# Will this change to a Trainium2 kernel pass its check?

The kernel runs 3 model parts in a row (w2v, aftf, olmo1) on the 8 cores of one Trainium2 chip. It is written with Tile and Bass and kept as a source tree under src/, which a build step joins into one file. The check builds it, runs it in the instruction-level simulator with the race detector on, and compares the outputs with a reference. The source before the change passes.

## The change

~~~diff
--- a/src/aftf/enter.py
+++ b/src/aftf/enter.py
@@ -6,7 +6,7 @@
     nc, a = K.nc, K.A
     sc = a["stg2"][0:64, 0, :]
     with section(K, "enter_aftf") as s:
-        ready = norms.mean_var(s, nc, sc, norms.stats(s, nc, x, sc))
+        ready = norms.mean_var(s, nc, sc)
         s.dve.wait(norms.rstd(s, nc, sc, EPS, a["power"][0:64, 0:1], ready))
         s.dve.tick(norms.normalize(nc, a["zg2"][:, :], x[:, :], sc))
         s.pool.tick(nc.gpsimd.tensor_tensor(out=a["xC"][:, :], in0=x[:, :], in1=a["bo2"][:, :], op=ALU.add))
--- a/src/aftf/groups.py
+++ b/src/aftf/groups.py
@@ -1,10 +1,10 @@
 from types import SimpleNamespace
 from src.aftf.config import BA, BM, BUP, EPS, GA, GM, MINE
-ENTER = SimpleNamespace(T=MINE, at=0, z="zg2", h="x1_s", vec="vec2", gain=GA, bias=BA, bank=0)
-PROJECT = SimpleNamespace(T=MINE, mix="mix2_d", w="wo2", x="xC", z="zg2", scratch="stg2", row=1, eps=EPS, after="bd2", bank=0)
+ENTER = SimpleNamespace(T=MINE, at=0, z="zg2", h="x1_s", vec="vec2", gain=GA, bias=BA, banks=(4, 5))
+PROJECT = SimpleNamespace(T=MINE, mix="mix2_d", w="wo2", x="xC", z="zg2", scratch="stg2", row=1, eps=EPS, after="bd2")
 def stripe(h):
     return SimpleNamespace(
-        T=32, at=32 * h, z="zg2", h=f"h2_s{h}", vec="vec2", gain=GM, bias=BM, bank=2 * h, hd=f"h2_d{h}", wup="wup2", hid=f"hid2_{h}", bup=BUP,
+        T=32, at=32 * h, z="zg2", h=f"h2_s{h}", vec="vec2", gain=GM, bias=BM, banks=((4, 5), (0, 2))[h], hd=f"h2_d{h}", wup="wup2", hid=f"hid2_{h}", bup=BUP,
         wdn="wdn2", ps=f"p2_{h}_s", pd=f"p2_{h}_d", x="xC", y="y2",
     )
 STRIPES = (stripe(0), stripe(1))
--- a/src/aftf/near.py
+++ b/src/aftf/near.py
@@ -3,26 +3,30 @@
 def columns(r):
     start = (0, 512, 896, 1152)[r]
     return slice(start, start + 512 - 128 * r)
-def run(K):
+def weigh(K):
     nc, a = K.nc, K.A
-    pos, nearT, m = a["pos"], a["nearT"], a["negmax"]
+    pos, m = a["pos"], a["negmax"]
     with section(K, "near") as s:
-        masked, emptied = [], []
         for t in range(4):
-            top = s.dve.tick(nc.vector.tensor_reduce(out=m[:, t : t + 1], in_=pos[:, t, :], axis=AX.X, op=ALU.max, negate=True))
-            s.act.wait(top)
+            s.act.wait(s.dve.tick(nc.vector.tensor_reduce(out=m[:, t : t + 1], in_=pos[:, t, :], axis=AX.X, op=ALU.max, negate=True)))
             ready = s.act.tick(nc.scalar.activation(out=pos[:, t, :], in_=pos[:, t, :], func=ACTF.Exp, bias=m[:, t : t + 1], scale=1.0))
             diag = pos[:, t, 128 * t : 128 * t + 128]
             s.pool.wait(ready)
-            masked.append(s.pool.tick(nc.gpsimd.affine_select(out=diag, in_=diag, pattern=[[-1, 128]], compare_op=ALU.is_ge, fill=0.0, base=0, channel_multiplier=1)))
+            s.pool.tick(nc.gpsimd.affine_select(out=diag, in_=diag, pattern=[[-1, 128]], compare_op=ALU.is_ge, fill=0.0, base=0, channel_multiplier=1))
+        s.last(s.act, m)
+        s.last(s.pool, pos)
+def flip(K):
+    nc, a = K.nc, K.A
+    pos, nearT = a["pos"], a["nearT"]
+    with section(K, "near_flip") as s:
+        emptied = []
         for r in range(4):
-            ps = a.half(4 + r % 2)
-            s.pe.wait(*masked, *emptied[r - 2 : r - 1])
+            ps = a.half(6 + r % 2)
+            s.pe.wait(*emptied[r - 2 : r - 1])
             for t in range(r, 4):
                 step = nc.tensor.transpose(ps[:, 128 * t : 128 * t + 128], pos[:, t, 128 * r : 128 * r + 128], a["ident"][:, :])
             s.dve.wait(s.pe.tick(step))
             emptied.append(s.dve.tick(nc.vector.tensor_copy(nearT[:, columns(r)], ps[:, 128 * r : 512])))
         s.last(s.pe, pos, a["ident"])
-        s.last(s.act, m)
-        s.last(s.dve, nearT, a.pair[2])
+        s.last(s.dve, nearT, a.pair[3])
 
--- a/src/common/consts.py
+++ b/src/common/consts.py
@@ -3,14 +3,16 @@
 PLAN = {
     "ident": (203 * KB, (128, 128), BF16, 0, 17),
     "power": (203 * KB + 256, (128, 8), F32, 0, 17),
+    "warm": (203 * KB + 288, (128, 8), F32, 0, 0),
     "ones": (204 * KB, (1, 512), BF16, 0, 17),
     "ident_f": (64 * KB + 512, (128, 128), F32, 0, 0),
 }
 def make(K):
+    K.nc.gpsimd.memset(K.A["power"][:, :], -0.5)
+    K.nc.scalar.copy(K.A["warm"][:, :], K.A["power"][:, :])
     nc, f, b = K.nc, K.A["ident_f"], K.A["ident"]
     nc.gpsimd.memset(f[:, :], 0.0)
     nc.gpsimd.affine_select(out=f[:, :], in_=f[:, :], pattern=[[-1, 128]], compare_op=ALU.not_equal, fill=1.0, base=0, channel_multiplier=1)
     nc.gpsimd.tensor_copy(b[:, :], f[:, :])
-    nc.gpsimd.memset(K.A["power"][:, :], -0.5)
     nc.gpsimd.memset(K.A["ones"][:, :], 1.0)
 
--- a/src/common/context.py
+++ b/src/common/context.py
@@ -13,9 +13,10 @@
     round: Any = None
     rank: Any = None
     def __post_init__(self):
-        self.rank = self.tc.nc.sync.partition_id()
         self.stream = Stream(self.tc)
         self.sems = [self.tc.alloc_semaphore("steps_" + e) for e in ENGINES]
+    def read_rank(self):
+        self.rank = self.nc.sync.partition_id()
     @property
     def nc(self):
         return self.tc.nc
--- a/src/common/finish.py
+++ b/src/common/finish.py
@@ -1,17 +1,21 @@
 from src.common.section import section
 from src.common.types import ALU
-def run(K, p):
+def run(K, p, stats=None):
     nc, a, T = K.nc, K.A, p.T
     x, y, rows = a[p.x], a[p.y], slice(p.at, p.at + T)
-    with section(K, "finish_" + p.y) as s:
+    with section(K, f"finish_{p.y}{p.at}") as s:
         for half in range(2):
-            ps, cols = a.bank(p.bank + half), slice(512 * half, 512 * half + 512)
+            ps, cols = a.bank(2 * half), slice(512 * half, 512 * half + 512)
             pd = a[f"{p.pd}{half}"]
             for j in range(4):
                 for r in range(8):
                     mm = nc.tensor.matmul(ps[rows, 128 * j : 128 * j + 128], lhsT=pd[:, r, T * j : T * j + T], rhs=a["ident"][:, :], start=r == 0, stop=r == 7)
             s.dve.wait(s.pe.tick(mm))
-            s.dve.tick(nc.vector.tensor_tensor(out=y[rows, cols], in0=x[rows, cols], in1=ps[rows, :], op=ALU.add))
+            done = s.dve.tick(nc.vector.tensor_tensor(out=y[rows, cols], in0=x[rows, cols], in1=ps[rows, :], op=ALU.add))
+            if stats:
+                s.dve.wait(done)
+                s.dve.tick(nc.vector.bn_stats(out=a[stats[0]][rows, stats[1], 2 + 6 * half : 8 + 6 * half], in_=y[rows, cols]))
+                s.last(s.dve, a[stats[0]])
             s.last(s.pe, pd, a["ident"])
-        s.last(s.dve, x, y, a.pair[p.bank // 2])
+        s.last(s.dve, x, y, a.pair[0], a.pair[1])
 
--- a/src/common/norms.py
+++ b/src/common/norms.py
@@ -2,13 +2,14 @@
 def stats(s, nc, x, sc):
     nc.vector.bn_stats(out=sc[:, 2:8], in_=x[:, 0:512])
     return s.dve.tick(nc.vector.bn_stats(out=sc[:, 8:14], in_=x[:, 512:1024]))
-def mean_var(s, nc, sc, ready):
-    s.dve.wait(ready)
+def mean_var(s, nc, sc, *ready):
+    s.dve.wait(*ready)
     return s.dve.tick(nc.vector.bn_aggr(out=sc[:, 0:2], in_=sc[:, 2:14].rearrange("p (a b) -> p a b", a=2)))
 def rstd(s, nc, sc, eps, power, ready):
+    v = sc[:, :, 1] if len(sc.shape) == 3 else sc[:, 1:2]
     s.pool.wait(ready)
-    s.pool.wait(s.pool.tick(nc.gpsimd.tensor_scalar(out=sc[:, 1:2], in0=sc[:, 1:2], scalar1=float(eps), scalar2=None, op0=ALU.add)))
-    return s.pool.tick(nc.gpsimd.tensor_tensor(out=sc[:, 1:2], in0=sc[:, 1:2], in1=power, op=ALU.pow))
+    s.pool.wait(s.pool.tick(nc.gpsimd.tensor_scalar(out=v, in0=v, scalar1=float(eps), scalar2=None, op0=ALU.add)))
+    return s.pool.tick(nc.gpsimd.tensor_tensor(out=v, in0=v, in1=power, op=ALU.pow))
 def shift(s, nc, sc, ready):
     s.pool.wait(ready)
     return s.pool.tick(nc.gpsimd.tensor_scalar(out=sc[:, 14:15], in0=sc[:, 0:1], scalar1=sc[:, 1:2], scalar2=-1.0, op0=ALU.mult, op1=ALU.mult))
--- a/src/common/project.py
+++ b/src/common/project.py
@@ -8,15 +8,15 @@
         for half in range(2):
             for r in range(8):
                 cols = slice(512 * half, 512 * half + 512)
-                mm = nc.tensor.matmul(a.bank(p.bank + half)[0:T, :], lhsT=mix[:, r, :], rhs=w[:, r, cols], start=r == 0, stop=r == 7)
-            s.pe.tick(mm)
-        s.last(s.pe, mix, w, a.pair[p.bank // 2])
+                mm = nc.tensor.matmul(a.bank(2 * half)[0:T, :], lhsT=mix[:, r, :], rhs=w[:, r, cols], start=r == 0, stop=r == 7)
+            s.free(s.pe.tick(mm), a.pair[half])
+        s.last(s.pe, mix, w)
 def norm(K, p):
     nc, a, T = K.nc, K.A, p.T
     x, z, sc = a[p.x], a[p.z], a[p.scratch][0:T, p.row, :]
     with section(K, "norm_" + p.x) as s:
         for half in range(2):
-            ps, cols = a.bank(p.bank + half), slice(512 * half, 512 * half + 512)
+            ps, cols = a.bank(2 * half), slice(512 * half, 512 * half + 512)
             s.dve.wait(s.dve.tick(nc.vector.tensor_tensor(out=x[:, cols], in0=x[:, cols], in1=ps[0:T, :], op=ALU.add)))
             ready = s.dve.tick(nc.vector.bn_stats(out=sc[:, 2 + 6 * half : 8 + 6 * half], in_=x[:, cols]))
         ready = norms.rstd(s, nc, sc, p.eps, a["power"][0:T, 0:1], norms.mean_var(s, nc, sc, ready))
@@ -24,14 +24,14 @@
         ready = s.dve.tick(norms.normalize(nc, z[0:T, :], x[:, :], sc))
         s.pool.wait(ready)
         s.pool.tick(nc.gpsimd.tensor_tensor(out=x[:, :], in0=x[:, :], in1=a[p.after][0:T, :], op=ALU.add))
-        s.last(s.dve, z, a.pair[p.bank // 2])
+        s.last(s.dve, z, a.pair[0], a.pair[1])
         s.last(s.pool, x, a[p.scratch], a["power"], a[p.after])
 def columns(K, p):
     nc, a, T = K.nc, K.A, p.T
     z, h, vec = a[p.z], a[p.h], a[p.vec]
     with section(K, "columns_" + p.h) as s:
         for half, clock in enumerate((s.dve, s.act)):
-            ps = a.half(p.bank + 2 + half)
+            ps = a.half(p.banks[half])
             for k in range(4):
                 x = z[p.at : p.at + T, :].rearrange("p (f k) -> p f k", k=8)[:, :, 4 * half + k]
                 step = nc.tensor.transpose(ps[:, T * k : T * k + T], x, a["ident"][p.at : p.at + T, p.at : p.at + T])
@@ -45,6 +45,6 @@
                 else:
                     step = nc.vector.tensor_scalar(out=out, in0=in_, scalar1=g, scalar2=b, op0=ALU.mult, op1=ALU.add)
             clock.tick(step)
-            s.last(clock, h, vec, a.pair[p.bank // 2 + 1])
+            s.last(clock, h, vec, a.pair[p.banks[half] // 2])
         s.last(s.pe, z, a["ident"])
 
--- a/src/olmo1/enter.py
+++ b/src/olmo1/enter.py
@@ -6,27 +6,31 @@
     nc, a = K.nc, K.A
     sc, z, x = a["stg2"][0:32, 2, :], a["zg2"], y[0:32, :]
     with section(K, "enter_olmo1") as s:
-        ready = norms.mean_var(s, nc, sc, norms.stats(s, nc, x, sc))
+        ready = norms.mean_var(s, nc, sc)
         s.dve.wait(norms.rstd(s, nc, sc, EPS, a["power"][0:32, 0:1], ready))
         s.dve.tick(norms.normalize(nc, z[0:32, :], x, sc))
         s.last(s.dve, y, z, a["stg2"])
         s.last(s.pool, a["power"])
 def columns(K):
     nc, a = K.nc, K.A
-    z, z3, vec, ps = a["zg2"], a["z3_s"], a["vec3"], a.half(2)
+    z, z3, vec = a["zg2"], a["z3_s"], a["vec3"]
+    x = z[0:32, :].rearrange("p (f k) -> p f k", k=8)
     with section(K, "columns_olmo1") as s:
-        for k in range(8):
-            x = z[0:32, :].rearrange("p (f k) -> p f k", k=8)[:, :, k]
-            step = nc.tensor.transpose(ps[:, 32 * k : 32 * k + 32], x, a["ident"][0:32, 0:32])
-        s.dve.wait(s.pe.tick(step))
-        for c in range(16):
-            src = ps[:, 32 * (c % 8) : 32 * (c % 8) + 32]
-            step = nc.vector.tensor_scalar(out=z3[:, c, :], in0=src, scalar1=vec[:, c : c + 1], scalar2=None, op0=ALU.mult)
-        s.dve.tick(step)
+        for half, clock in enumerate((s.dve, s.act)):
+            ps = a.half(4 + half)
+            for k in range(4):
+                step = nc.tensor.transpose(ps[:, 32 * k : 32 * k + 32], x[:, :, 4 * half + k], a["ident"][0:32, 0:32])
+            clock.wait(s.pe.tick(step))
+            for k in range(8):
+                c, src = 8 * (k // 4) + 4 * half + k % 4, ps[:, 32 * (k % 4) : 32 * (k % 4) + 32]
+                if half:
+                    step = nc.scalar.mul(z3[:, c, :], src, vec[:, c : c + 1])
+                else:
+                    step = nc.vector.tensor_scalar(out=z3[:, c, :], in0=src, scalar1=vec[:, c : c + 1], scalar2=None, op0=ALU.mult)
+            s.free(clock.tick(step), z3, a.pair[2], vec)
         for h in range(2):
             step = nc.vector.tensor_copy(a["y2c"][:, 4 * h : 4 * h + 4, :].rearrange("p s n -> p (s n)"), a["y2"][0:32, :])
         s.dve.tick(step)
         s.last(s.pe, z, a["ident"])
-        s.last(s.dve, vec, a["y2"], a["y2c"])
-        s.free((s.dve, 1), z3, a.pair[1])
+        s.last(s.dve, a["y2"], a["y2c"])
 
--- a/src/schedule.py
+++ b/src/schedule.py
@@ -24,17 +24,20 @@
     a, load_ = K.A, K.stream.issue
     A, B, (C, D), P = GROUP["A"], GROUP["B"], aftf_groups.STRIPES, aftf_groups.PROJECT
     load_(K, "first", load.first(K))
-    load.vectors(K)
-    load_(K, "heads", load.heads(K) + aftf_load.positions(K) + load.kept(K))
+    K.read_rank()
+    load.norm_vectors(K)
     consts.make(K)
+    load_(K, "heads", load.entered(K) + load.heads(K) + aftf_load.positions(K) + load.kept(K))
+    load.other_vectors(K)
     with exchange.round_of(K, 6, "h0_1", "mixA_d", "mixB_d", "hA_d", "pA_d0", "pA_d1"):
         load.cast(K, 0, 16)
         w2v_enter.run(K)
         gather(K, "h0_1", "h0_s")
         load.biases(K)
         load.cast(K, 16, 39)
+        near.weigh(K)
         qkv.run(K, 0)
-        near.run(K)
+        near.flip(K)
         load.residual(K)
         qkv.run(K, 1, load.second(K) + aftf_load.early(K))
         aftf_load.vectors(K)
@@ -48,17 +51,17 @@
         project.norm(K, A)
         project.columns(K, A)
         gather(K, "hA_d", "hA_s")
-        attend.steps(K, both, 6)
+        attend.steps(K, both, 4)
         mlp.run(K, A, range(4), loads=olmo1_load.gate_up(K, 0) + olmo1_load.gate_up(K, 1))
         mlp.run(K, A, downs=range(4), beside=both)
+        scatter(K, "pA_d0", "pA_s0")
+        mlp.run(K, A, downs=range(4, 8), beside=both)
+        scatter(K, "pA_d1", "pA_s1")
         scatter(K, "mixB_d", "mixB_s")
-        scatter(K, "pA_d0", "pA_s0")
-        mlp.run(K, A, downs=range(4, 8))
-        scatter(K, "pA_d1", "pA_s1")
         aftf_load.cast(K)
         olmo1_load.cast(K)
     with exchange.round_of(K, 6, "x1_d", "hB_d", "mix2_d", "h2_d0", "h2_d1", "y0_root"):
-        finish.run(K, A)
+        finish.run(K, A, ("stg2", 0))
         enter.run(K, a["yA"])
         project.matmuls(K, B)
         project.columns(K, aftf_groups.ENTER)
@@ -84,7 +87,7 @@
         mlp.run(K, C, downs=range(4, 8))
         scatter(K, "p2_0_d1", "p2_0_s1")
         mlp.run(K, D, range(4))
-        finish.run(K, C)
+        finish.run(K, C, ("stg2", 2))
         olmo1_enter.run(K, a["y2"])
         mlp.run(K, B, downs=(4, 5))
         olmo1_enter.columns(K)
@@ -95,6 +98,7 @@
         for name in ("pB_{}0", "pB_{}1", "p2_1_{}0", "p2_1_{}1"):
             scatter(K, name.format("d"), name.format("s"))
         gateup.quarter(K, 0, olmo1_load.gate_up(K, 2) + olmo1_load.gate_up(K, 3))
+        gateup.quarter(K, 1)
         finish.run(K, B)
         finish.run(K, D)
     with exchange.round_of(K, 9, "y0_root", "y1_root", "res3", "hid3_d0", "hid3_d1", "hid3_d2", "hid3_d3", "y2_root0", "y2_root1"):
@@ -102,12 +106,11 @@
         down.selector(K)
         load_(K, "olmo1_4", olmo1_load.down(K, 2) + olmo1_load.down(K, 3))
         for q in range(4):
-            if q:
+            if q > 1:
                 gateup.quarter(K, q)
             gather(K, f"hid3_d{q}", f"hid3_s{q}")
-            if q == 1:
-                stores.send_stripes(K, a["y0_root"], w2v.B.stripes, a["yB"])
-                stores.send_stripes(K, a["y1_root"], ((0, 1), (256, 1)), a["y2"])
+        stores.send_stripes(K, a["y0_root"], w2v.B.stripes, a["yB"])
+        stores.send_stripes(K, a["y1_root"], ((0, 1), (256, 1)), a["y2"])
         stores.store(K, 0, a["y0_root"])
         stores.store(K, 1, a["y1_root"])
         for i in range(2):
--- a/src/w2v/enter.py
+++ b/src/w2v/enter.py
@@ -5,27 +5,50 @@
 from src.w2v.load import BA, GA
 TILES, ROWS = 5, 80
 def run(K):
-    nc, a = K.nc, K.A
+    nc, a, st = K.nc, K.A, K.A["st1"]
     with section(K, "enter_w2v") as s:
-        seen = [stats(K, s, t) for t in range(2)]
-        rows = norms.stats(s, nc, a["xe1"], a["st1"][0:ROWS, TILES, :])
-        z = [normalize(K, s, t, seen[t]) for t in range(2)]
-        seen.append(stats(K, s, 2))
-        row_columns(K, s, rows, lambda: seen.append(stats(K, s, 3)))
-        seen.append(stats(K, s, 4))
-        z += [normalize(K, s, t, seen[t]) for t in range(2, TILES)]
-        flip(K, s, z)
+        first = std(K, s, 0, 3, [stats(K, s, t) for t in range(3)][-1])
+        more = [stats(K, s, t) for t in (3, 4)][-1]
+        for t in (0, 1, 2):
+            flip(K, s, t, normalize(K, s, t, first))
+        second = std(K, s, 3, 5, more)
+        rows = norms.stats(s, nc, a["xe1"], st[0:ROWS, TILES, :])
+        for t in (3, 4):
+            flip(K, s, t, normalize(K, s, t, second))
+        sc = st[0:ROWS, TILES, :]
+        ready = norms.rstd(s, nc, sc, EPS, a["power"][0:ROWS, 0:1], norms.mean_var(s, nc, sc, rows))
+        full = s.pe.n
+        for k in range(8):
+            empty(K, s, (s.act, s.dve)[k % 2], a["h0_0"][:, k, :], a.half(k)[:, 0:BLOCK], k, (s.pe, full))
+        s.dve.wait(ready)
+        s.pe.wait(s.dve.tick(norms.normalize(nc, a["xe1"][:, :], a["xe1"][:, :], sc)))
+        row_columns(K, s)
         s.last(s.pe, a["ident"], a["xe1"], *(a[f"xt{t}"] for t in range(TILES)))
-        s.last(s.pool, a["st1"], a["power"])
+        s.last(s.pool, st, a["power"])
         for e in (s.act, s.dve):
-            s.last(e, a["h0_0"], a["h0_s"], a["vec1"], a["st1"], a.pair[0], a.pair[1])
+            s.last(e, a["h0_0"], a["h0_s"], a["vec1"], st, *a.pair)
 def stats(K, s, t):
     return norms.stats(s, K.nc, K.A[f"xt{t}"], K.A["st1"][:, t, :])
+def std(K, s, t0, t1, ready):
+    nc, st = K.nc, K.A["st1"]
+    for t in range(t0, t1):
+        ready = norms.mean_var(s, nc, st[:, t, :], ready)
+    ready = norms.rstd(s, nc, st[:, t0:t1, :], EPS, K.A["power"][:, 0 : t1 - t0], ready)
+    odd = t0 + 1 - t0 % 2
+    return norms.shift(s, nc, st[:, odd, :], ready)
 def normalize(K, s, t, ready):
     nc, x, sc = K.nc, K.A[f"xt{t}"][:, :], K.A["st1"][:, t, :]
-    ready = norms.rstd(s, nc, sc, EPS, K.A["power"][:, 0:1], norms.mean_var(s, nc, sc, ready))
-    s.act.wait(norms.shift(s, nc, sc, ready))
+    if t % 2 == 0:
+        s.dve.wait(ready)
+        return s.dve.tick(norms.normalize(nc, x, x, sc))
+    s.act.wait(ready)
     return s.act.tick(nc.scalar.activation(out=x, in_=x, func=ACTF.Identity, bias=sc[:, 14:15], scale=sc[:, 1:2]))
+def flip(K, s, t, ready):
+    nc, x = K.nc, K.A[f"xt{t}"][:, :].rearrange("p (f k) -> p f k", k=8)
+    s.pe.wait(ready)
+    for k in range(8):
+        step = nc.tensor.transpose(K.A.half(k)[:, 128 * t : 128 * t + 128], x[:, :, k], K.A["ident"][:, :])
+    return s.pe.tick(step)
 def empty(K, s, clock, out, in_, k, full):
     nc, vec = K.nc, K.A["vec1"]
     g, b = vec[:, GA + k : GA + k + 1], vec[:, BA + k : BA + k + 1]
@@ -33,29 +56,15 @@
     if clock is s.act:
         return s.act.tick(nc.scalar.activation(out=out, in_=in_, func=ACTF.Identity, bias=b, scale=g))
     return s.dve.tick(nc.vector.tensor_scalar(out=out, in0=in_, scalar1=g, scalar2=b, op0=ALU.mult, op1=ALU.add))
-def row_columns(K, s, ready, between):
-    nc, a, sc = K.nc, K.A, K.A["st1"][0:ROWS, TILES, :]
-    x = a["xe1"]
-    ready = norms.rstd(s, nc, sc, EPS, a["power"][0:ROWS, 0:1], norms.mean_var(s, nc, sc, ready))
-    s.dve.wait(ready)
-    s.pe.wait(s.dve.tick(norms.normalize(nc, x[:, :], x[:, :], sc)))
-    between()
+def row_columns(K, s):
+    nc, a = K.nc, K.A
+    x = a["xe1"][:, :].rearrange("p (f k) -> p f k", k=8)
+    s.pe.wait((s.act, s.act.n), (s.dve, s.dve.n - 1))
     for half, clock in enumerate((s.act, s.dve)):
-        ps = a.half(2 + half)
+        ps = a.half(6 + half)
         for k in range(4):
-            c = x[:, :].rearrange("p (f k) -> p f k", k=8)[:, :, 4 * half + k]
-            step = nc.tensor.transpose(ps[:, ROWS * k : ROWS * k + ROWS], c, a["ident"][0:ROWS, 0:ROWS])
+            step = nc.tensor.transpose(ps[:, ROWS * k : ROWS * k + ROWS], x[:, :, 4 * half + k], a["ident"][0:ROWS, 0:ROWS])
         full = s.pe.tick(step)
         for k in range(4):
             empty(K, s, clock, a["h0_s"][:, 4 * half + k, :], ps[:, ROWS * k : ROWS * k + ROWS], 4 * half + k, full)
-def flip(K, s, z):
-    nc, a, emptied = K.nc, K.A, []
-    s.pe.wait(*z)
-    for k in range(8):
-        ps = a.half(k % 2)[:, 0:BLOCK]
-        s.pe.wait(*emptied[k - 2 : k - 1])
-        for t in range(TILES):
-            x = a[f"xt{t}"][:, :].rearrange("p (f k) -> p f k", k=8)[:, :, k]
-            step = nc.tensor.transpose(ps[:, 128 * t : 128 * t + 128], x, a["ident"][:, :])
-        emptied.append(empty(K, s, (s.act, s.dve)[k % 2], a["h0_0"][:, k, :], ps, k, s.pe.tick(step)))
 
--- a/src/w2v/groups.py
+++ b/src/w2v/groups.py
@@ -1,11 +1,11 @@
 from types import SimpleNamespace
 from src.w2v.config import A, B, EPS
 from src.w2v.load import BM, BUP, GM
-def names(g, bank):
+def names(g, banks):
     n = g.name
     return SimpleNamespace(
         T=g.mine, mix=f"mix{n}_d", w="wo1", x="x" + n, z="zg", h=f"h{n}_s", scratch="stg1", row="AB".index(n), vec="vec1", gain=GM, bias=BM, eps=EPS,
-        after="bd1", bank=bank, hd=f"h{n}_d", wup="wup1", hid="hid" + n, bup=BUP, wdn="wdn1", ps=f"p{n}_s", pd=f"p{n}_d", y="y" + n, at=0,
+        after="bd1", banks=banks, hd=f"h{n}_d", wup="wup1", hid="hid" + n, bup=BUP, wdn="wdn1", ps=f"p{n}_s", pd=f"p{n}_d", y="y" + n, at=0,
     )
-GROUP = {"A": names(A, 0), "B": names(B, 0)}
+GROUP = {"A": names(A, (5, 7)), "B": names(B, (4, 5))}
 
--- a/src/w2v/load.py
+++ b/src/w2v/load.py
@@ -4,10 +4,11 @@
 from src.w2v.config import A, B, rows
 GA, BA, BQ, BK, BV, GM, BM, BUP = 0, 8, 16, 17, 18, 19, 27, 35
 def first(K):
-    x, xe, xt = K.ins["w2v_x"], K.A["xe1"], [K.A[f"xt{t}"] for t in range(5)]
-    tiles = [(xt[t], xt[t][:, :], x[128 * t : 128 * t + 128, :]) for t in range(5)]
-    rest = [(xe, xe[0:64, :], x[bass.ds(K.rank * 64 + 640, 64), :]), (xe, xe[64:80, :], x[bass.ds(K.rank * 16 + 1152, 16), :])]
-    return tiles[:2] + rest + tiles[2:]
+    x, xt = K.ins["w2v_x"], [K.A[f"xt{t}"] for t in range(5)]
+    return [(xt[t], xt[t][:, :], x[128 * t : 128 * t + 128, :]) for t in range(5)]
+def entered(K):
+    x, xe = K.ins["w2v_x"], K.A["xe1"]
+    return [(xe, xe[0:64, :], x[bass.ds(K.rank * 64 + 640, 64), :]), (xe, xe[64:80, :], x[bass.ds(K.rank * 16 + 1152, 16), :])]
 def kept(K):
     out = []
     for g in (A, B):
@@ -19,11 +20,15 @@
     return [folded(K, f"w{n}1", "w2v_w_" + n) for n in "vkq"]
 def second(K):
     return [blocked(K, "wo1", "w2v_w_o"), folded(K, "wup1", "w2v_w_up"), blocked(K, "wdn1", "w2v_w_down")]
-def vectors(K):
+def norm_vectors(K):
+    vectors(K, (("g_a", GA, 8), ("b_a", BA, 8)))
+def other_vectors(K):
     nc, i, s = K.nc, K.ins, K.A["vec1_b"]
-    for name, c, n in (("g_a", GA, 8), ("b_a", BA, 8), ("b_v", BV, 1), ("b_k", BK, 1), ("b_q", BQ, 1), ("g_m", GM, 8), ("b_m", BM, 8)):
-        nc.scalar.dma_start(out=s[:, c : c + n], in_=i["w2v_" + name][:].rearrange("(p k) -> p k", k=n))
+    vectors(K, (("b_v", BV, 1), ("b_k", BK, 1), ("b_q", BQ, 1), ("g_m", GM, 8), ("b_m", BM, 8)))
     nc.scalar.dma_start(out=s[:, BUP : BUP + 4], in_=i["w2v_b_up"][:].rearrange("(j p) -> p j", p=128), allow_slow_non_contiguous=True)
+def vectors(K, names):
+    for name, c, n in names:
+        K.nc.scalar.dma_start(out=K.A["vec1_b"][:, c : c + n], in_=K.ins["w2v_" + name][:].rearrange("(p k) -> p k", k=n))
 def cast(K, c0, c1):
     K.nc.gpsimd.tensor_copy(K.A["vec1"][:, c0:c1], K.A["vec1_b"][:, c0:c1])
 def biases(K):
~~~

## Review

The diff moves PSUM banks, moves sections and reduces attend.steps from 6 to 4 in src/schedule.py. This look reads src/schedule.py to learn the order of the sections around each hunk: what runs between near.weigh and near.flip, and what stands around attend.steps and the scatters?

~~~text
$ cat -n src/schedule.py | sed -n '1,80p'
1	from src.aftf import enter, mix, near
2	from src.aftf import groups as aftf_groups
3	from src.aftf import load as aftf_load
4	from src.aftf import plan as aftf_plan
5	from src.common import arena, consts, exchange, finish, mlp, project, stores
6	from src.common.context import Kernel
7	from src.olmo1 import down, gateup
8	from src.olmo1 import enter as olmo1_enter
9	from src.olmo1 import load as olmo1_load
10	from src.olmo1 import plan as olmo1_plan
11	from src.w2v import attend, load, qkv
12	from src.w2v import enter as w2v_enter
13	from src.w2v import config as w2v
14	from src.w2v import plan as w2v_plan
15	from src.w2v.groups import GROUP
16	PLAN = {**consts.PLAN, **w2v_plan.PLAN, **aftf_plan.PLAN, **olmo1_plan.PLAN}
17	def run(tc, ins, outs):
18	    nc = tc.nc
19	    with nc.sbuf_tensor("arena", [128, arena.SIZE // 4], arena.F32) as slab:
20	        K = Kernel(tc, ins, outs, arena.Arena(nc, slab, PLAN))
21	        with tc.manual_schedule():
22	            stages(K)
23	def stages(K):
24	    a, load_ = K.A, K.stream.issue
25	    A, B, (C, D), P = GROUP["A"], GROUP["B"], aftf_groups.STRIPES, aftf_groups.PROJECT
26	    load_(K, "first", load.first(K))
27	    load.vectors(K)
28	    load_(K, "heads", load.heads(K) + aftf_load.positions(K) + load.kept(K))
29	    consts.make(K)
30	    with exchange.round_of(K, 6, "h0_1", "mixA_d", "mixB_d", "hA_d", "pA_d0", "pA_d1"):
31	        load.cast(K, 0, 16)
32	        w2v_enter.run(K)
33	        gather(K, "h0_1", "h0_s")
34	        load.biases(K)
35	        load.cast(K, 16, 39)
36	        qkv.run(K, 0)
37	        near.run(K)
38	        load.residual(K)
39	        qkv.run(K, 1, load.second(K) + aftf_load.early(K))
40	        aftf_load.vectors(K)
41	        olmo1_load.vectors(K)
42	        aftf_load.biases(K)
43	        both = attend.Attend(K, (w2v.A, w2v.B))
44	        attend.steps(K, both, 12)
45	        scatter(K, "mixA_d", "mixA_s")
46	        attend.steps(K, both, 4)
47	        project.matmuls(K, A)
48	        project.norm(K, A)
49	        project.columns(K, A)
50	        gather(K, "hA_d", "hA_s")
51	        attend.steps(K, both, 6)
52	        mlp.run(K, A, range(4), loads=olmo1_load.gate_up(K, 0) + olmo1_load.gate_up(K, 1))
53	        mlp.run(K, A, downs=range(4), beside=both)
54	        scatter(K, "mixB_d", "mixB_s")
55	        scatter(K, "pA_d0", "pA_s0")
56	        mlp.run(K, A, downs=range(4, 8))
57	        scatter(K, "pA_d1", "pA_s1")
58	        aftf_load.cast(K)
59	        olmo1_load.cast(K)
60	    with exchange.round_of(K, 6, "x1_d", "hB_d", "mix2_d", "h2_d0", "h2_d1", "y0_root"):
61	        finish.run(K, A)
62	        enter.run(K, a["yA"])
63	        project.matmuls(K, B)
64	        project.columns(K, aftf_groups.ENTER)
65	        x1 = gather(K, "x1_d", "x1_s", later=True)
66	        project.norm(K, B)
67	        project.columns(K, B)
68	        x1()
69	        gather(K, "hB_d", "hB_s")
70	        mix.run(K, aftf_load.late(K))
71	        scatter(K, "mix2_d", "mix2_s")
72	        stores.send_stripes(K, a["y0_root"], w2v.A.stripes, a["yA"])
73	        mlp.run(K, B, range(3))
74	        project.matmuls(K, P)
75	        project.norm(K, P)
76	        mlp.run(K, B, (3,))
77	        for p in (C, D):
78	            project.columns(K, p)
79	            gather(K, p.hd, p.h)
80	        mlp.run(K, B, downs=(0, 1, 2, 3))
~~~

src/schedule.py:44-56 showed attend steps at 12, 4 and 6, and mlp.run with beside=both once, before the scatter of mixB_s at line 54; near.run stands between the two qkv runs (lines 36-39). From the changed counts at line 51, this look follows the attend call: how many steps are there, which banks do they use, and what finishes mixB_s?

~~~text
$ cat -n src/w2v/attend.py | sed -n '1,80p'
1	from src.common.section import section
2	from src.common.types import ACTF, ALU, AX
3	from src.w2v.config import BLOCK
4	def units(g, b):
5	    q0, n = g.spans[b]
6	    return [(g, b, e, q0 + 128 * i, 128 * i) for i in range(n // 128) for e in range(2)] + [(g, b, None, q0 + n - 64, n - 64)]
7	def pieces(g, b):
8	    q, end = g.spans[b][0], sum(g.spans[b])
9	    while q < end:
10	        stop = min(end, (q // 256 + 1) * 256)
11	        yield q - g.spans[b][0], q // 256, q % 256 // 32, (stop - q) // 32
12	        q = stop
13	class Attend:
14	    def __init__(self, K, groups):
15	        self.K, self.s, self.i = K, None, 0
16	        self.todo = [u for g in groups for b in range(2) for u in units(g, b)]
17	        self.exps, self.scaled, self.flipped, self.copied, self.mixed = [], [], [], [], []
18	    def into(self, s, flips):
19	        assert len(self.flipped) == len(self.copied) or self.flipped[-1][1] in flips, "transposes wait in a bank that is given up"
20	        self.s, self.flips = s, flips
21	    def ends(self, i):
22	        return 0 <= i < len(self.todo) and (i + 1 == len(self.todo) or self.todo[i + 1][:2] != self.todo[i][:2])
23	    def step(self):
24	        K, s, i, n = self.K, self.s, self.i, len(self.todo)
25	        if 0 <= i - 4 < n:
26	            self.copied.append(copy(K, s, self.todo[i - 4], i - 4, *self.flipped[i - 4]))
27	        if i < n:
28	            self.exps.append(weigh(K, s, self.todo[i], i, self.exps[-2:-1], [m for m, _ in self.flipped[i - 4 : i - 3]]))
29	        if 0 <= i - 3 < n:
30	            n_free = len(self.flips) - 1
31	            bank = self.flips[(i - 3) % len(self.flips)]
32	            self.flipped.append(flip(K, s, i - 3, bank, self.scaled[i - 3], self.copied[-1 - n_free : -n_free or None]))
33	        if 0 <= i - 1 < n:
34	            self.scaled.append(scale(K, s, i - 1, self.exps[i - 1]))
35	        if self.ends(i - 4):
36	            self.mixed.append(mix(K, s, *self.todo[i - 4][:2], self.copied[-2:], self.mixed[-1:]))
37	        self.i += 1
38	def weigh(K, s, unit, i, pair_free, p_free):
39	    nc, a = K.nc, K.A
40	    g, b, e, q0, _ = unit
41	    q, kT, pair, p, att = a["q" + g.name], a["kT"], a.pair[i % 2], a[f"p{i % 4}"], a["att1"]
42	    st = att[:, i, :]
43	    s.pe.wait(*pair_free)
44	    for half in range(2):
45	        c = BLOCK * b + 320 * half
46	        for e1 in (0, 1) if e is None else (e,):
47	            rows = slice(64 * e1, 64 * e1 + 64)
48	            out, cols = (pair[rows, half, 0:320], slice(q0, q0 + 64)) if e is None else (pair[:, half, 0:320], slice(q0, q0 + 128))
49	            step = nc.tensor.matmul(out, lhsT=q[rows, cols], rhs=kT[rows, c : c + 320], start=True, stop=True)
50	    s.dve.wait(s.pe.tick(step))
51	    top = s.dve.tick(nc.vector.tensor_reduce(out=st[:, 0:1], in_=pair[:, :, 0:320], axis=AX.XY, op=ALU.max, negate=True))
52	    s.act.wait(top, *p_free)
53	    out = p[:, :].rearrange("p (h c) -> p h c", h=2)
54	    s.last(s.pe, q, kT)
55	    s.last(s.act, pair, att, p)
56	    return s.act.tick(nc.scalar.activation(out=out, in_=pair[:, :, 0:320], func=ACTF.Exp, bias=st[:, 0:1], scale=1.0, accum_out=st[:, 1:2]))
57	def scale(K, s, i, ready):
58	    nc, p, att = K.nc, K.A[f"p{i % 4}"], K.A["att1"]
59	    st = att[:, i, :]
60	    s.dve.wait(ready)
61	    s.dve.wait(s.dve.tick(nc.vector.reciprocal(st[:, 2:3], st[:, 1:2])))
62	    s.last(s.dve, p, att)
63	    return s.dve.tick(nc.vector.tensor_scalar(out=p[:, :], in0=p[:, :], scalar1=st[:, 2:3], scalar2=None, op0=ALU.mult))
64	def flip(K, s, i, bank, ready, bank_free):
65	    nc, p, ps = K.nc, K.A[f"p{i % 4}"], K.A.half(bank)
66	    s.pe.wait(ready, *bank_free)
67	    for r in range(5):
68	        step = nc.tensor.transpose(ps[:, 128 * r : 128 * r + 128], p[:, 128 * r : 128 * r + 128], K.A["ident"][:, :])
69	    s.last(s.pe, p, K.A["ident"], K.A.pair[bank // 2])
70	    return s.pe.tick(step), bank
71	def copy(K, s, unit, i, ready, bank):
72	    nc, a = K.nc, K.A
73	    _, b, e, _, c = unit
74	    cols = a.half(bank)[:, 0:640].rearrange("p (r t) -> p r t", r=5)
75	    clock, put = (s.dve, nc.vector.tensor_copy) if i % 4 == 3 else (s.act, nc.scalar.copy)
76	    clock.wait(ready)
77	    for e1 in (0, 1) if e is None else (e,):
78	        pT, n = a[f"pT{2 * b + e1}"], 64 if e is None else 128
79	        step = put(pT[:, :, c : c + n], cols[:, :, 64 * e1 : 64 * e1 + 64] if e is None else cols)
80	        s.last(clock, pT, a.pair[bank // 2])
~~~

Attend.step (src/w2v/attend.py:23-37) lags by one, three and four steps, weigh alternates a.pair[0] and a.pair[1], and flip takes the bank from self.flips, whose list was not shown. This look reads on in the same file: which banks do steps and beside use, and how is the end of the mixing checked?

~~~text
$ cat -n src/w2v/attend.py | sed -n '80,130p'
80	        s.last(clock, pT, a.pair[bank // 2])
81	    return clock.tick(step)
82	def mix(K, s, g, b, ready, bank_free):
83	    nc, a, n = K.nc, K.A, g.spans[b][1]
84	    out, mixed = a.bank(5)[:, 0:n], a[f"mix{g.name}_s"]
85	    s.pe.wait(*ready, *bank_free)
86	    for r in range(5):
87	        for e in range(2):
88	            rows, pT = slice(64 * e, 64 * e + 64), a[f"pT{2 * b + e}"]
89	            step = nc.tensor.matmul(out[rows, :], lhsT=a["v"][:, 5 * b + r, rows], rhs=pT[:, r, 0:n], start=r == 0, stop=r == 4)
90	            s.last(s.pe, pT, a["v"])
91	    s.dve.wait(s.pe.tick(step))
92	    for c, h, s0, ns in pieces(g, b):
93	        step = nc.vector.tensor_copy(mixed[:, s0 : s0 + ns, 32 * h : 32 * h + 32], out[:, c : c + 32 * ns].rearrange("p (s i) -> p s i", i=32))
94	    s.last(s.dve, mixed, a.pair[2])
95	    return s.dve.tick(step)
96	def steps(K, attend, n):
97	    with section(K, f"attend{attend.i}") as s:
98	        attend.into(s, (4, 6))
99	        for _ in range(n):
100	            attend.step()
~~~

The step function's user mlp.run takes beside=both in the diff at src/schedule.py; this look asks which lines of the tree name beside, spans, banks and step calls, so that the number of steps can be counted?

~~~text
$ grep -rnE 'beside|spans|\.step\(|\.into\(|KB = |banks|\.bank\(|\.half\(|\.pair' src
src/olmo1/down.py:10:    sel, res, y, out = a["sel"], a["res3"], a[f"y3_{i}"], a.bank(4 + 2 * i)[:, 0:256]
src/olmo1/down.py:22:        s.last(s.dve, y, a.pair[2 + i])
src/olmo1/gateup.py:9:            ps, sg = a.pair[(2 * q + j) % 4], a[f"sg{j}"]
src/olmo1/gateup.py:22:            s.free(done, a.pair[(2 * q + j) % 4], sg)
src/olmo1/plan.py:2:KB = 1024
src/olmo1/enter.py:16:    z, z3, vec, ps = a["zg2"], a["z3_s"], a["vec3"], a.half(2)
src/olmo1/enter.py:31:        s.free((s.dve, 1), z3, a.pair[1])
src/schedule.py:53:        mlp.run(K, A, downs=range(4), beside=both)
src/common/arena.py:22:        self.pair = [nc.alloc_psum_tensor(f"pair{i}", [128, 2, 512], F32) for i in range(PAIRS)]
src/common/arena.py:26:        return self.pair[i // 2][:, i % 2, :]
src/common/arena.py:28:        return self.pair[i // 2][:, i % 2, :].bitcast(BF16)
src/common/mlp.py:12:        return self.K.A.bank(6 + (self.i - 1) % 2)[:, 0:n]
src/common/mlp.py:16:def up(K, s, p, banks, tiles):
src/common/mlp.py:21:            ps = banks.take(nr * T)
src/common/mlp.py:28:            s.last(s.act, hid, a[p.vec], a.pair[3])
src/common/mlp.py:29:            banks.give(s.act.tick(nc.scalar.activation(out=out, in_=ps, func=ACTF.Gelu_apprx_tanh, bias=b)))
src/common/mlp.py:31:def down(K, s, p, banks, tiles):
src/common/mlp.py:34:    s.pe.wait(*banks.emptied[-1:])
src/common/mlp.py:37:            ps = banks.take(nr * T)
src/common/mlp.py:40:            e, copy = ((s.dve, nc.vector.tensor_copy), (s.act, nc.scalar.copy))[banks.i % 2]
src/common/mlp.py:44:            s.last(e, out, a.pair[3])
src/common/mlp.py:45:            banks.give(e.tick(copy(out[:, r0 : r0 + nr, T * (j % 4) : T * (j % 4) + T], ps.rearrange("p (s t) -> p s t", t=T))))
src/common/mlp.py:47:def run(K, p, ups=(), downs=(), beside=None, loads=()):
src/common/mlp.py:50:        banks = Banks(K, s)
src/common/mlp.py:51:        if beside:
src/common/mlp.py:52:            beside.into(s, (4,))
src/common/mlp.py:53:        for other, steps in ((None, up(K, s, p, banks, ups)), (beside, down(K, s, p, banks, downs))):
src/common/mlp.py:55:                if banks.i == 1:
src/common/mlp.py:58:                    other.step()
src/common/project.py:11:                mm = nc.tensor.matmul(a.bank(p.bank + half)[0:T, :], lhsT=mix[:, r, :], rhs=w[:, r, cols], start=r == 0, stop=r == 7)
src/common/project.py:13:        s.last(s.pe, mix, w, a.pair[p.bank // 2])
src/common/project.py:19:            ps, cols = a.bank(p.bank + half), slice(512 * half, 512 * half + 512)
src/common/project.py:27:        s.last(s.dve, z, a.pair[p.bank // 2])
src/common/project.py:34:            ps = a.half(p.bank + 2 + half)
src/common/project.py:48:            s.last(clock, h, vec, a.pair[p.bank // 2 + 1])
src/common/consts.py:2:KB = 1024
src/common/finish.py:8:            ps, cols = a.bank(p.bank + half), slice(512 * half, 512 * half + 512)
src/common/finish.py:16:        s.last(s.dve, x, y, a.pair[p.bank // 2])
src/aftf/mix.py:8:    ps = a.bank(bank)
src/aftf/mix.py:25:        step = nc.tensor.matmul(K.A.bank(bank)[:, 128 * r : 512], lhsT=src[:, r, :], rhs=K.A["nearT"][:, columns(r)], start=r == 0, stop=r == 3, skip_group_check=True)
(74 lines in all)
~~~

The read before showed flips (4, 6) in src/w2v/attend.py:98 and mix on bank 5 at line 84, and the grep one bank (4,) in src/common/mlp.py:52; whether the attention ends in mlp.run stays open until mlp.py and w2v/config.py are read. The sections in the diff place waits between engines: how do s.last, s.free and the tick counts order one section after another?

~~~text
$ cat -n src/common/section.py | sed -n '1,80p'
1	from contextlib import contextmanager
2	ENGINES = ("tensor", "scalar", "vector", "gpsimd")
3	def whole(t):
4	    return t[tuple(slice(None) for _ in t.shape)]
5	class Clock:
6	    def __init__(self, section, engine, sem):
7	        self.section, self.engine, self.sem, self.n, self.seen = section, engine, sem, 0, {}
8	    def tick(self, step):
9	        step.then_inc(self.sem, 1)
10	        self.n += 1
11	        return self, self.n
12	    def wait(self, *marks):
13	        for clock, n in marks:
14	            if clock.section is self.section and self.seen.get(clock, 0) < n:
15	                self.seen[clock] = n
16	                self.engine.wait_ge(clock.sem, n)
17	class Section:
18	    def __init__(self, nc, sems, done):
19	        self.done, self.at_end, self.loads = done, {}, {}
20	        self.sp = Clock(self, nc.sync, None)
21	        self.clocks = [Clock(self, getattr(nc, e), sem) for e, sem in zip(ENGINES, sems)]
22	        self.pe, self.act, self.dve, self.pool = self.clocks
23	    def free(self, mark, *tensors):
24	        self.done.setdefault((mark[0].sem, mark[1]), []).extend(map(whole, tensors))
25	    def last(self, clock, *tensors):
26	        for t in tensors:
27	            self.at_end[clock, t.name] = t
28	    def close(self):
29	        for (clock, _), t in self.at_end.items():
30	            self.free((clock, clock.n), t)
31	        for c in self.clocks:
32	            if c.n:
33	                self.done.setdefault((c.sem, c.n), [])
34	@contextmanager
35	def section(K, name):
36	    done = {}
37	    with K.nc.named_scope(name), K.tc.tile_critical(name=name, done=done):
38	        s = Section(K.nc, K.sems, done)
39	        yield s
40	        s.close()
~~~

From the diff, attend.steps drops from 6 to 4 and the downs in mlp.run now carry beside=both twice. This look opens src/common/mlp.py: how many attend steps does one call of mlp.run make, and what asserts or drains remain at its end?

~~~text
$ cat -n src/common/mlp.py | sed -n '1,70p'
1	from src.common.section import section
2	from src.common.types import ACTF
3	def chunks(T):
4	    n = 8 if 8 * T <= 512 else 4
5	    return [(r, n) for r in range(0, 8, n)]
6	class Banks:
7	    def __init__(self, K, s):
8	        self.K, self.s, self.i, self.emptied = K, s, 0, []
9	    def take(self, n):
10	        self.s.pe.wait(*self.emptied[-2:-1] if self.i > 1 else ())
11	        self.i += 1
12	        return self.K.A.bank(6 + (self.i - 1) % 2)[:, 0:n]
13	    def give(self, mark):
14	        self.emptied.append(mark)
15	        return mark
16	def up(K, s, p, banks, tiles):
17	    nc, a, T = K.nc, K.A, p.T
18	    h, w, hid = a[p.hd], a[p.wup], a[p.hid]
19	    for j in tiles:
20	        for r0, nr in chunks(T):
21	            ps = banks.take(nr * T)
22	            for k in range(8):
23	                cols = h[:, r0 : r0 + nr, T * k : T * k + T]
24	                mm = nc.tensor.matmul(ps, lhsT=w[:, k, 128 * j : 128 * j + 128], rhs=cols, start=k == 0, stop=k == 7)
25	            s.act.wait(s.pe.tick(mm))
26	            b, out = a[p.vec][:, p.bup + j : p.bup + j + 1], hid[:, j, r0 * T : r0 * T + nr * T]
27	            s.last(s.pe, h, w)
28	            s.last(s.act, hid, a[p.vec], a.pair[3])
29	            banks.give(s.act.tick(nc.scalar.activation(out=out, in_=ps, func=ACTF.Gelu_apprx_tanh, bias=b)))
30	            yield
31	def down(K, s, p, banks, tiles):
32	    nc, a, T = K.nc, K.A, p.T
33	    w, hid = a[p.wdn], a[p.hid]
34	    s.pe.wait(*banks.emptied[-1:])
35	    for j in tiles:
36	        for r0, nr in chunks(T):
37	            ps = banks.take(nr * T)
38	            for k in range(4):
39	                mm = nc.tensor.matmul(ps, lhsT=w[:, k, 128 * j : 128 * j + 128], rhs=hid[:, k, r0 * T : r0 * T + nr * T], start=k == 0, stop=k == 3)
40	            e, copy = ((s.dve, nc.vector.tensor_copy), (s.act, nc.scalar.copy))[banks.i % 2]
41	            e.wait(s.pe.tick(mm))
42	            out = a[f"{p.ps}{j // 4}"]
43	            s.last(s.pe, w, hid)
44	            s.last(e, out, a.pair[3])
45	            banks.give(e.tick(copy(out[:, r0 : r0 + nr, T * (j % 4) : T * (j % 4) + T], ps.rearrange("p (s t) -> p s t", t=T))))
46	            yield
47	def run(K, p, ups=(), downs=(), beside=None, loads=()):
48	    a = K.A
49	    with section(K, f"mlp_{p.hid}_{len(ups)}{len(downs)}") as s:
50	        banks = Banks(K, s)
51	        if beside:
52	            beside.into(s, (4,))
53	        for other, steps in ((None, up(K, s, p, banks, ups)), (beside, down(K, s, p, banks, downs))):
54	            for _ in steps:
55	                if banks.i == 1:
56	                    K.stream.put(K, s, loads, (s.pe, 1))
57	                if other:
58	                    other.step()
~~~

The unit list is built from g.spans in src/w2v/attend.py:4-6 and 16. This look asks in src/w2v/config.py which spans there are, in order to count units.

~~~text
$ grep -rnE . src/w2v/config.py
1:from dataclasses import dataclass
2:from concourse import bass
3:D, HEADS, HD, HID = 1024, 16, 64, 4096
4:BLOCK, BLOCKS, TOKENS = 640, 2, 1280
5:EPS = 1e-5
6:@dataclass(frozen=True)
7:class Group:
8:    name: str
9:    stripes: tuple
10:    spans: tuple
11:    @property
12:    def tokens(self):
13:        return 256 * len(self.stripes)
14:    @property
15:    def mine(self):
16:        return 32 * len(self.stripes)
17:A = Group("A", ((1, 2), (513, 2)), ((0, 320), (320, 192)))
18:B = Group("B", ((0, 2), (512, 2), (1024, 1)), ((0, 320), (320, 448)))
19:def rows(ap, first, step, start, n):
20:    if step == 1:
21:        return ap[bass.ds(start + first, n), :]
22:    return ap.rearrange("(n two) d -> n two d", two=2)[bass.ds(start + first // 2, n), first % 2, :]
~~~

Spans of 320 and 192, then 320 and 448, give 5+3+5+7 = 20 units, and A has one chunk per down (8*64 = 512), so four downs make four steps: 12+4+4+4 = 24 reach the last mix at i-4 = 19. Open hazards: reordered exchanges, tile lifetimes, bank releases, cross-section order. How does exchange.py count the moved scatters and sends?

~~~text
$ cat -n src/common/exchange.py | sed -n '1,80p'
1	from contextlib import contextmanager
2	from concourse import mybir
3	from concourse.replica_groups import get_cc_xor_peer_info
4	from src.common.section import whole
5	from src.common.types import CORES, GROUPS
6	@contextmanager
7	def round_of(K, transfers, *filled):
8	    outs = [whole(K.A[n]) for n in filled]
9	    with K.tc.collective(replica_groups=GROUPS, shared_outs=outs, sems=transfers) as cc:
10	        K.round = (cc, iter(cc.sems))
11	        yield
12	        assert next(K.round[1], None) is None, "the round has transfers left"
13	def send(K, dst, src, later, **how):
14	    cc, sems = K.round
15	    arrived = next(sems)
16	    with K.nc.named_scope("send_" + src.tensor.name):
17	        inc = cc.remote_dma_broadcast_einops(dst, src, remote_sem=arrived, **how)
18	        if later:
19	            return lambda: cc.wait_inc(arrived, inc, acquire=[dst], block_collective=True)
20	        cc.wait_inc(arrived, inc, acquire=[dst])
21	def gather(K, dst, src, later=False):
22	    flat = src if len(src.shape) == 2 else src.rearrange("p k t -> p (k t)")
23	    return send(K, dst, flat, later, repeat="R p c -> S p R c")
24	def scatter(K, dst, src, later=False):
25	    return send(K, dst, src, later, rearrange="R p S c -> S p R c")
26	def to_root(K, dst, parts):
27	    cc, sems = K.round
28	    arrived = next(sems)
29	    for place, src in parts(0):
30	        K.nc.gpsimd.dma_start(out=place, in_=src)
31	    for arm in K.tc.SwitchCoreId([mybir.EngineType.Pool], n=128):
32	        rank = arm.logical % CORES
33	        if rank:
34	            peer = get_cc_xor_peer_info(arm.logical, rank)
35	            for place, src in parts(rank):
36	                cc.remote_dma(place, src, remote_sem=arrived, pid=peer.peer_pid, routing_id=peer.peer_routing_id, dma_engine_mask=peer.peer_dma_mask)
37	        else:
38	            masks = [get_cc_xor_peer_info(arm.logical + r, r).peer_dma_mask for r in range(1, CORES)]
39	            cc.wait_entry_barrier(synchronizes=[whole(dst)])
40	            cc.wait_inc(arrived, len(parts(0)) * sum(m.bit_count() for m in masks), acquire=[whole(dst)])
~~~

src/common/exchange.py:14-28 showed that each transfer takes the next semaphore of its round, so order alone fixes it, and the changed order keeps six transfers; no count is shared. Quarter 1, xe1 and stg2 are now used at other times, and warm is a new tile. Where do the plans in src place tiles by KB offset, and which tiles share those bytes?

~~~text
$ grep -rnE '^ +"?.*(hid3_s|sg\{?|sg0|stg2|xe1|xt|pos"|negmax|nearT|st1|h0_|KB|base|yA|yB|y2)' src/olmo1/plan.py
6:    **{f"gate{i}": (GATE_AT[i] * KB, (128, 2, 8, 256), BF16, (2, 2, 12, 15)[i], 16) for i in range(4)},
7:    **{f"upw{i}": (GATE_AT[i] * KB + 8 * KB, (128, 2, 8, 256), BF16, (2, 2, 12, 15)[i], 16) for i in range(4)},
8:    **{f"dn{i}": (DOWN_AT[i] * KB, (128, 8, 2, 256), BF16, (13, 13, 14, 14)[i], 17) for i in range(4)},
9:    "z3_s": (67 * KB, (128, 16, 32), BF16, 15, 16),
10:    "z3_d": (135 * KB, (128, 8, 512), BF16, 11, 16),
11:    "sel": (44 * KB, (32, 224), BF16, 14, 17),
12:    "sel_f": (45 * KB, (32, 224), F32, 14, 14),
13:    "res3": (20 * KB, (32, 8, 256), BF16, 16, 17),
14:    **{f"hid3_s{q}": ((62 + q) * KB, (128, 2, 256), BF16, 16, 17) for q in range(4)},
15:    **{f"hid3_d{q}": ((102 + 8 * q) * KB, (128, 8, 512), BF16, 16, 17) for q in range(4)},
16:    "sg0": (193 * KB, (128, 256), F32, 16, 16),
17:    "sg1": (194 * KB, (128, 256), F32, 16, 16),
18:    **{f"y3_{i}": (66 * KB + 512 * i, (128, 256), BF16, 17, 17) for i in range(2)},
19:    "y2c": (16 * KB, (32, 8, 256), BF16, 15, 17),
20:    "vec3": (197 * KB + 320, (128, 16), F32, 0, 15),
21:    "vec3_b": (197 * KB + 384, (128, 16), BF16, 0, 5),
~~~

src/olmo1/plan.py:14 and 16-17 place hid3_s1 at 63 KB in stages 16 to 17 and sg0, sg1 at 193 and 194 KB in stage 16; the other plans were not shown. Since quarter 1 now writes before finish of B and D, this look follows the arena: are overlapping tiles ordered by the library, and is xe1 or stg2 read after another tile takes its bytes?

~~~text
$ cat -n src/common/arena.py | sed -n '1,50p'
1	from src.common.types import BF16, F32
2	SIZE = 207 * 1024
3	PAIRS = 4
4	def width(shape, dtype):
5	    n = 4 if dtype == F32 else 2
6	    for d in shape[1:]:
7	        n *= d
8	    return n
9	def check(plan):
10	    rows = [(o, o + width(s, t), a, b, n) for n, (o, s, t, a, b) in plan.items()]
11	    for i, (lo, hi, a, b, n) in enumerate(rows):
12	        assert hi <= SIZE and lo % 32 == 0, f"{n} ends at {hi}"
13	        for lo2, hi2, a2, b2, n2 in rows[:i]:
14	            assert hi <= lo2 or hi2 <= lo or b < a2 or b2 < a, f"{n} and {n2} share bytes in stages {max(a, a2)}..{min(b, b2)}"
15	class Arena:
16	    def __init__(self, nc, slab, plan):
17	        check(plan)
18	        base = nc.lookup_mloc(slab).addr
19	        self.t = {n: nc.alloc_sbuf_tensor_at(n, list(s), t, offset=base + o) for n, (o, s, t, _, _) in plan.items()}
20	        for name, shape in (("y0_root", [1280, 1024]), ("y1_root", [512, 1024]), ("y2_root0", [128, 2048]), ("y2_root1", [128, 2048])):
21	            self.t[name] = nc.dram_tensor(name, shape, BF16)
22	        self.pair = [nc.alloc_psum_tensor(f"pair{i}", [128, 2, 512], F32) for i in range(PAIRS)]
23	    def __getitem__(self, name):
24	        return self.t[name]
25	    def bank(self, i):
26	        return self.pair[i // 2][:, i % 2, :]
27	    def half(self, i):
28	        return self.pair[i // 2][:, i % 2, :].bitcast(BF16)
~~~

src/common/arena.py:9-14 goes by the stage ranges written in the plans, so a use moved outside its range is not refused by that check. With four steps, scale(19) and its read of att1 (src/w2v/attend.py:57-63) now fall in the downs, after the gate loads. Where and until which stage do att1, p3, mixB_s, xe1 and pos lie?

~~~text
$ cat -n src/w2v/plan.py | sed -n '1,60p'
1	from src.common.types import BF16, F32
2	KB = 1024
3	PLAN = {
4	    **{f"xt{t}": ((46 + 2 * t) * KB, (128, 1024), BF16, 0, 0) for t in range(5)},
5	    "xe1": (56 * KB, (80, 1024), BF16, 0, 0),
6	    "h0_s": (58 * KB, (128, 8, 80), BF16, 0, 1),
7	    "h0_0": (0, (128, 8, 640), BF16, 0, 1),
8	    "h0_1": (10 * KB, (128, 8, 640), BF16, 0, 1),
9	    "wq1": (121 * KB, (128, 8, 128), BF16, 0, 1),
10	    "wk1": (123 * KB, (128, 8, 128), BF16, 0, 1),
11	    "wv1": (125 * KB, (128, 8, 128), BF16, 0, 1),
12	    "vT": (190 * KB, (128, 640), BF16, 1, 1),
13	    "qA": (135 * KB, (128, 512), BF16, 1, 6),
14	    "qB": (136 * KB, (128, 768), BF16, 1, 6),
15	    "kT": (137 * KB + 512, (128, 1280), BF16, 1, 6),
16	    "v": (140 * KB, (128, 10, 128), BF16, 1, 6),
17	    "p0": (142 * KB + 512, (128, 640), BF16, 2, 6),
18	    "p1": (142 * KB + 1792, (128, 640), BF16, 2, 6),
19	    "p2": (142 * KB + 3072, (128, 640), BF16, 2, 6),
20	    "p3": (142 * KB + 4352, (128, 640), BF16, 2, 6),
21	    **{f"pT{i}": ((181 * KB, 147 * KB + 512)[i // 2] + 4480 * (i % 2), (128, 5, 448), BF16, 2, 6) for i in range(4)},
22	    "wo1": (70 * KB, (128, 8, 1024), BF16, 0, 7),
23	    "wup1": (86 * KB, (128, 8, 512), BF16, 0, 9),
24	    "wdn1": (94 * KB, (128, 4, 1024), BF16, 0, 11),
25	    "xA": (102 * KB, (64, 1024), F32, 0, 8),
26	    "xB": (106 * KB, (96, 1024), F32, 0, 13),
27	    "xAb": (110 * KB, (64, 1024), BF16, 0, 1),
28	    "xBb": (112 * KB, (96, 1024), BF16, 0, 1),
29	    "mixA_s": (114 * KB, (128, 8, 64), BF16, 2, 4),
30	    "mixA_d": (115 * KB, (128, 8, 64), BF16, 0, 4),
31	    "mixB_s": (116 * KB, (128, 8, 96), BF16, 3, 7),
32	    "mixB_d": (117 * KB + 512, (128, 8, 96), BF16, 0, 7),
33	    "hA_s": (121 * KB, (128, 8, 64), BF16, 4, 6),
34	    "hB_s": (122 * KB, (128, 8, 96), BF16, 7, 9),
35	    "hA_d": (127 * KB, (128, 8, 512), BF16, 0, 6),
36	    "hB_d": (143 * KB, (128, 8, 768), BF16, 7, 9),
37	    "hidA": (159 * KB, (128, 4, 512), BF16, 6, 6),
38	    "hidB": (159 * KB, (128, 4, 768), BF16, 9, 11),
39	    **{f"pA_s{h}": (165 * KB + 4096 * h, (128, 8, 256), BF16, 6, 8) for h in range(2)},
40	    **{f"pA_d{h}": (173 * KB + 4096 * h, (128, 8, 256), BF16, 0, 8) for h in range(2)},
41	    **{f"pB_s{h}": (181 * KB + 6144 * h, (128, 8, 384), BF16, 11, 13) for h in range(2)},
42	    **{f"pB_d{h}": (143 * KB + 6144 * h, (128, 8, 384), BF16, 11, 13) for h in range(2)},
43	    "yA": (193 * KB, (64, 1024), BF16, 8, 10),
44	    "yB": (195 * KB, (96, 1024), BF16, 13, 14),
45	    "vec1_b": (199 * KB, (128, 40), BF16, 0, 1),
46	    "vec1": (197 * KB, (128, 40), F32, 0, 13),
47	    "bo1": (66 * KB, (96, 1024), BF16, 0, 1),
48	    "bd1": (68 * KB, (96, 1024), BF16, 0, 13),
49	    "st1": (62 * KB + 512, (128, 6, 16), F32, 0, 1),
50	    "stg1": (197 * KB + 768, (128, 2, 16), F32, 4, 13),
51	    "att1": (63 * KB, (128, 20, 4), F32, 2, 6),
52	    "zg": (64 * KB, (96, 1024), BF16, 4, 7),
53	}
~~~

src/w2v/plan.py:13-20 and 51 keep att1, p0 to p3 and qA to kT through stage 6, to which hidA belongs, so the later scale stays inside its lifetime; xB, pB_d0 and yB lie clear of hid3_s1 at 63 KB and of sg0 and sg1. From plan imports at src/schedule.py:4, where do pos, negmax, nearT, stg2, y2, xC and p2_1_d lie?

~~~text
$ cat -n src/aftf/plan.py | sed -n '1,60p'
1	from src.common.types import BF16, F32
2	KB = 1024
3	PLAN = {
4	    "pos": (42 * KB, (128, 4, 512), BF16, 0, 9),
5	    "nearT": (156 * KB + 256, (128, 1280), BF16, 0, 10),
6	    "wq2": (22 * KB, (128, 8, 128), BF16, 0, 10),
7	    "wk2": (24 * KB, (128, 8, 128), BF16, 0, 10),
8	    "wv2": (20 * KB, (128, 8, 128), BF16, 0, 10),
9	    "wup2": (26 * KB, (128, 8, 512), BF16, 0, 14),
10	    "wdn2": (34 * KB, (128, 4, 1024), BF16, 0, 14),
11	    "wo2": (70 * KB, (128, 8, 1024), BF16, 8, 12),
12	    "x1_s": (123 * KB + 512, (128, 8, 64), BF16, 8, 10),
13	    "x1_d": (135 * KB, (128, 8, 512), BF16, 7, 10),
14	    "heT": (62 * KB, (128, 512), BF16, 10, 10),
15	    "hvT": (63 * KB, (128, 512), BF16, 10, 10),
16	    "sig": (64 * KB, (128, 512), BF16, 10, 10),
17	    "heN": (65 * KB, (128, 4, 128), BF16, 10, 10),
18	    "hvN": (66 * KB, (128, 4, 128), BF16, 10, 10),
19	    "rden": (114 * KB, (128, 512), F32, 10, 10),
20	    "mix2_s": (119 * KB, (128, 8, 64), BF16, 10, 12),
21	    "mix2_d": (120 * KB, (128, 8, 64), BF16, 10, 12),
22	    "xC": (110 * KB, (64, 1024), F32, 8, 15),
23	    "zg2": (205 * KB, (64, 1024), BF16, 8, 15),
24	    **{f"h2_s{h}": (124 * KB + 512 + 512 * h, (128, 8, 32), BF16, 12, 14) for h in range(2)},
25	    **{f"h2_d{h}": ((127 + 4 * h) * KB, (128, 8, 256), BF16, 10, 14) for h in range(2)},
26	    **{f"hid2_{h}": ((155 + 2 * h) * KB, (128, 4, 256), BF16, 14, 14) for h in range(2)},
27	    **{f"p2_{h}_s{j}": ((165 + 4 * h + 2 * j) * KB, (128, 8, 128), BF16, 14, 15) for h in range(2) for j in range(2)},
28	    **{f"p2_{h}_d{j}": ((173 + 4 * h + 2 * j) * KB, (128, 8, 128), BF16, 10, 15) for h in range(2) for j in range(2)},
29	    "y2": (42 * KB, (64, 1024), BF16, 15, 17),
30	    "bo2": (199 * KB, (64, 1024), BF16, 5, 8),
31	    "bd2": (201 * KB, (64, 1024), BF16, 5, 15),
32	    "vec2": (197 * KB + 160, (128, 40), F32, 0, 15),
33	    "vec2_b": (198 * KB, (128, 40), BF16, 0, 7),
34	    "stg2": (197 * KB + 512, (128, 3, 16), F32, 4, 15),
35	    "negmax": (198 * KB + 512, (128, 8), F32, 0, 10),
36	    "bkrow": (198 * KB + 128, (1, 128), BF16, 0, 10),
37	}
~~~

src/aftf/plan.py:4-35 answered the placement: pos, nearT, negmax, stg2 and y2 have stage ranges covering the moved uses, and no tile of that plan still needed at quarter 1 touches 63 KB. tile_critical, gateup.py and the moved partition read remain unread. Does the changed kernel pass its check?

## Verdict

1. Attention: src/w2v/config.py:17-18 gives 5+3+5+7 = 20 units. The new steps through the first four downs are 12+4+4+4 = 24, so the last mix (i-4 = 19) ends before mixB_s is scattered. Steps 24 to 27 do nothing. Step 19 flips unit 16 into bank 4, so into(s, (4,)) holds; bank 6 is copied at step 19. att1 and p3 live through stage 6.
2. Project A columns use banks 5 and 7, while the pending transpose of unit 12 is in bank 4.
3. w2v enter fills eight banks; the row transposes in banks 6 and 7 wait for the act tick of k = 6 and, through the wait for the later dve normalize, for the dve tick of k = 7. The shift on odd tiles follows rstd on pool, and even tiles wait for the same mark.
4. near.weigh marks pos by pool and negmax by act; near.flip relies on the section order for pos. Both tiles are placed through stages 9 and 10.
5. Exchange: each transfer takes its own semaphore (src/common/exchange.py:14-15), so the reorder mixes no counts.
6. Quarter 1 writes hid3_s1 at 63 KB; xB, yB, xC, bd2, p2_1_d and y2 lie elsewhere. warm starts at 203 KB + 288, where power ends.
7. Open: tile_critical's waits, gateup.py, and the partition read inside the manual schedule were not read. The section order weighs most; earlier sections, such as scale(15) at step 16, depend on it likewise. It likely holds, so the kernel likely passes.

Forecast: passes.

## The check

~~~text
tile_stack_w2v_aftf_olmo1.py: 35 modules, 1148 lines
Relative error of output 0 in the simulator: 3.564e-03
Relative error of output 1 in the simulator: 4.761e-03
Relative error of output 2 in the simulator: 5.763e-03
1 passed
~~~

## What the pass rests on

The changed kernel passed with relative errors 3.564e-03, 4.761e-03 and 5.763e-03. The change put the row transposes in banks 6 and 7, which the block transposes had filled before. This look reads src/w2v/enter.py as it now stands: which wait keeps the row transposes from overwriting bank 6 while the scalar engine still reads it, and does another wait cover it?

~~~text
$ cat -n src/w2v/enter.py | sed -n '1,72p'
1	from src.common import norms
2	from src.common.section import section
3	from src.common.types import ACTF, ALU
4	from src.w2v.config import BLOCK, EPS
5	from src.w2v.load import BA, GA
6	TILES, ROWS = 5, 80
7	def run(K):
8	    nc, a, st = K.nc, K.A, K.A["st1"]
9	    with section(K, "enter_w2v") as s:
10	        first = std(K, s, 0, 3, [stats(K, s, t) for t in range(3)][-1])
11	        more = [stats(K, s, t) for t in (3, 4)][-1]
12	        for t in (0, 1, 2):
13	            flip(K, s, t, normalize(K, s, t, first))
14	        second = std(K, s, 3, 5, more)
15	        rows = norms.stats(s, nc, a["xe1"], st[0:ROWS, TILES, :])
16	        for t in (3, 4):
17	            flip(K, s, t, normalize(K, s, t, second))
18	        sc = st[0:ROWS, TILES, :]
19	        ready = norms.rstd(s, nc, sc, EPS, a["power"][0:ROWS, 0:1], norms.mean_var(s, nc, sc, rows))
20	        full = s.pe.n
21	        for k in range(8):
22	            empty(K, s, (s.act, s.dve)[k % 2], a["h0_0"][:, k, :], a.half(k)[:, 0:BLOCK], k, (s.pe, full))
23	        s.dve.wait(ready)
24	        s.pe.wait(s.dve.tick(norms.normalize(nc, a["xe1"][:, :], a["xe1"][:, :], sc)))
25	        row_columns(K, s)
26	        s.last(s.pe, a["ident"], a["xe1"], *(a[f"xt{t}"] for t in range(TILES)))
27	        s.last(s.pool, st, a["power"])
28	        for e in (s.act, s.dve):
29	            s.last(e, a["h0_0"], a["h0_s"], a["vec1"], st, *a.pair)
30	def stats(K, s, t):
31	    return norms.stats(s, K.nc, K.A[f"xt{t}"], K.A["st1"][:, t, :])
32	def std(K, s, t0, t1, ready):
33	    nc, st = K.nc, K.A["st1"]
34	    for t in range(t0, t1):
35	        ready = norms.mean_var(s, nc, st[:, t, :], ready)
36	    ready = norms.rstd(s, nc, st[:, t0:t1, :], EPS, K.A["power"][:, 0 : t1 - t0], ready)
37	    odd = t0 + 1 - t0 % 2
38	    return norms.shift(s, nc, st[:, odd, :], ready)
39	def normalize(K, s, t, ready):
40	    nc, x, sc = K.nc, K.A[f"xt{t}"][:, :], K.A["st1"][:, t, :]
41	    if t % 2 == 0:
42	        s.dve.wait(ready)
43	        return s.dve.tick(norms.normalize(nc, x, x, sc))
44	    s.act.wait(ready)
45	    return s.act.tick(nc.scalar.activation(out=x, in_=x, func=ACTF.Identity, bias=sc[:, 14:15], scale=sc[:, 1:2]))
46	def flip(K, s, t, ready):
47	    nc, x = K.nc, K.A[f"xt{t}"][:, :].rearrange("p (f k) -> p f k", k=8)
48	    s.pe.wait(ready)
49	    for k in range(8):
50	        step = nc.tensor.transpose(K.A.half(k)[:, 128 * t : 128 * t + 128], x[:, :, k], K.A["ident"][:, :])
51	    return s.pe.tick(step)
52	def empty(K, s, clock, out, in_, k, full):
53	    nc, vec = K.nc, K.A["vec1"]
54	    g, b = vec[:, GA + k : GA + k + 1], vec[:, BA + k : BA + k + 1]
55	    clock.wait(full)
56	    if clock is s.act:
57	        return s.act.tick(nc.scalar.activation(out=out, in_=in_, func=ACTF.Identity, bias=b, scale=g))
58	    return s.dve.tick(nc.vector.tensor_scalar(out=out, in0=in_, scalar1=g, scalar2=b, op0=ALU.mult, op1=ALU.add))
59	def row_columns(K, s):
60	    nc, a = K.nc, K.A
61	    x = a["xe1"][:, :].rearrange("p (f k) -> p f k", k=8)
62	    s.pe.wait((s.act, s.act.n), (s.dve, s.dve.n - 1))
63	    for half, clock in enumerate((s.act, s.dve)):
64	        ps = a.half(6 + half)
65	        for k in range(4):
66	            step = nc.tensor.transpose(ps[:, ROWS * k : ROWS * k + ROWS], x[:, :, 4 * half + k], a["ident"][0:ROWS, 0:ROWS])
67	        full = s.pe.tick(step)
68	        for k in range(4):
69	            empty(K, s, clock, a["h0_s"][:, 4 * half + k, :], ps[:, ROWS * k : ROWS * k + ROWS], 4 * half + k, full)
~~~

The read answered that src/w2v/enter.py:62 holds the act mark; line 24 makes PE wait only for the dve normalize, which follows rstd on pool and the dve ticks of k = 1, 3, 5 and 7, but not the act tick of k = 6. How does the check end when line 62 no longer waits for the scalar engine?

At src/w2v/enter.py:62 the mark (s.act, s.act.n) keeps the PE row transposes into bank 6 (lines 64-66) behind the scalar engine's read of that bank for k = 6 (lines 21-22). The wait at line 24 covers the dve reads through the later dve tick, so bank 7 stays guarded. Without the act mark, no wait shown in this section orders the PE writes after that read, and the kernel should fail with a race in pair3 between a tensor-engine transpose and a scalar-engine activation.

~~~diff
--- a/src/w2v/enter.py
+++ b/src/w2v/enter.py
@@ -59,7 +59,7 @@
 def row_columns(K, s):
     nc, a = K.nc, K.A
     x = a["xe1"][:, :].rearrange("p (f k) -> p f k", k=8)
-    s.pe.wait((s.act, s.act.n), (s.dve, s.dve.n - 1))
+    s.pe.wait((s.dve, s.dve.n - 1))
     for half, clock in enumerate((s.act, s.dve)):
         ps = a.half(6 + half)
         for k in range(4):
~~~

Data race: the race detector likely stops the run with a RaceCondition on pair3, bank 6, between the transpose at src/w2v/enter.py:66 and the activation at line 57 for k = 6.

~~~text
tile_stack_w2v_aftf_olmo1.py: 35 modules, 1148 lines
E   concourse.bass_interp.WorkerRaceCondition: Worker process crashed during simulation: 1 (exit code 1), 3 (exit code 1), 4 (exit code 1), 5 (exit code 1), 6 (exit code 1), 7 (exit code 1), 8 (exit code 1)
E   Worker 1 raised bass_rust.PsumBankConflict: PSUM bank conflict (core 0): Activation READ(pair3) and the earlier PE WRITE(pair3) both use PSUM bank 6, partitions 0-31, and nothing orders them: the earlier instruction is PE instruction #44 and engine Activation is only synchronized with PE instructions through #40. Two engines may not access one 2048-byte PSUM bank within the same 32-partition quadrant at the same time, reads included and whether or not their bytes overlap (here partitions 0-127 on PE and 0-127 on Activation): the bank is one single-ported RAM per partition and the hardware does not arbitrate. On trn2 the NEFF runs to completion and NRT reports TRAINIUM_NC_ERROR_TYPE_PSUM_COLLISION (NRT_EXEC_COMPLETED_WITH_ERR, code 1004), a colliding read can return corrupted data and a colliding Activation or DVE write is mostly dropped; measured for every pairing of a PE write, an Activation read or write and a DVE read or write in one block, clean across quadrants and across banks. Order the two with a semaphore wait, or put them on different banks. (neuron-cc's scheduler fence
E   Prior Instruction I-416 :  PE Matmult out=[dt.bfloat16@pair3_set+240:[[2048, 128], [1, 80]]] in=[dt.bfloat16@timed_kernel/ident_94_set:[[128, 80], [1, 80]], dt.bfloat16@timed_kernel/xe1_104_set+3:[[1024, 80], [8, 128]]] start_tensor_calc=True stop_tensor_calc=True is_transpose=True tile_size=(128, 128) tile_position=(0, 0)  update:S[steps_tensor]++1 layer=timed_kernel/enter_w2v
E   Current Instruction I-408 : ACT Activation out=[dt.bfloat16@timed_kernel/h0_0_106_set+3840:[[5120, 128], [1, 640]]] in=[dt.bfloat16@pair3_set:[[2048, 128], [1, 640]], dt.float32@timed_kernel/vec1_152_set+14:[[40, 128], [1, 1]], dt.float32@timed_kernel/vec1_152_set+6:[[40, 128], [1, 1]], 0] func=ActivationFunctionType.Identity  update:S[steps_scalar]++1 layer=timed_kernel/enter_w2v
E   Prior WRITE AP: PhysicalAccessPattern(ap=[[2048, 128], [1, 80]], offset=240, dtype=dt.bfloat16, dynamic_ap_info=None, memref='pair3', memsetref='pair3_set', shape_register=None, bass_ap=None)
E   Current READ AP: PhysicalAccessPattern(ap=[[2048, 128], [1, 640]], offset=0, dtype=dt.bfloat16, dynamic_ap_info=None, memref='pair3', memsetref='pair3_set', shape_register=None, bass_ap=None)
E   Prior Instruction Traceback:
E     File "test_sim_stack_w2v_aftf_olmo1.py", line 1161, in test_tile_stack_w2v_aftf_olmo1
E       _rtest()
E     File "test_sim_stack_w2v_aftf_olmo1.py", line 867, in test_tile_stack_w2v_aftf_olmo1
E       _ret = tile_stack_w2v_aftf_olmo1_kernel(tc, ins, outs)
E     File "src/main.py:6, in tile_stack_w2v_aftf_olmo1_kernel
E       schedule__run(tc, ins, outs)
E     File "src/schedule.py:22, in schedule__run
E       schedule__stages(K)
E     File "src/schedule.py:34, in schedule__stages
E       w2v_enter__run(K)
E     File "src/w2v/enter.py:25, in w2v_enter__run
E       w2v_enter__row_columns(K, s)
E     File "src/w2v/enter.py:66, in w2v_enter__row_columns
E       step = nc.tensor.transpose(ps[:, w2v_enter__ROWS * k : w2v_enter__ROWS * k + w2v_enter__ROWS], x[:, :, 4 * half + k], a["ident"][0:w2v_enter__ROWS, 0:w2v_enter__ROWS])
E   Current Instruction Traceback:
E     File "test_sim_stack_w2v_aftf_olmo1.py", line 1161, in test_tile_stack_w2v_aftf_olmo1
E       _rtest()
E     File "test_sim_stack_w2v_aftf_olmo1.py", line 867, in test_tile_stack_w2v_aftf_olmo1
E       _ret = tile_stack_w2v_aftf_olmo1_kernel(tc, ins, outs)
E     File "src/main.py:6, in tile_stack_w2v_aftf_olmo1_kernel
E       schedule__run(tc, ins, outs)
E     File "src/schedule.py:22, in schedule__run
E       schedule__stages(K)
E     File "src/schedule.py:34, in schedule__stages
E       w2v_enter__run(K)
E     File "src/w2v/enter.py:22, in w2v_enter__run
E       w2v_enter__empty(K, s, (s.act, s.dve)[k % 2], a["h0_0"][:, k, :], a.half(k)[:, 0:w2v_config__BLOCK], k, (s.pe, full))
E     File "src/w2v/enter.py:57, in w2v_enter__empty
E       return s.act.tick(nc.scalar.activation(out=out, in_=in_, func=common_types__ACTF.Identity, bias=b, scale=g))
E   (The other workers' errors are in this exception's `raised`, and on stderr.)
1 failed
~~~

## Why

In src/w2v/enter.py the change lets the block transposes fill all eight banks, and the row transposes then reuse banks 6 and 7, both in pair3. At line 62 PE waits for the last scalar tick, the read of bank 6 for k = 6. The vector normalize awaited at line 24 does not cover that tick. Without the scalar mark the run failed with a PsumBankConflict on bank 6, between the transpose at line 66 and the activation at line 57. That isolates this wait; the runs do not isolate the attention counts, moved loads or early quarter 1.

In enter_w2v, transposes refilling a PSUM bank were held behind the engine that emptied it, in the source before and in the version that passed; dropping the scalar part of that wait failed.

Read before the verdict: src/schedule.py:1-80, src/w2v/attend.py:1-80, src/w2v/attend.py:80-130, src/common/section.py:1-80, src/common/mlp.py:1-70, src/common/exchange.py:1-80, src/common/arena.py:1-50, src/w2v/plan.py:1-60, src/aftf/plan.py:1-60.
